# Will this change to a Trainium2 kernel pass its check?

The kernel runs 3 model parts in a row (falcon3, mt5d, qwen306) on the 8 cores of one Trainium2 chip. It is written with Tile and Bass and kept as a source tree under src/, which a build step joins into one file. The check builds it, runs it in the instruction-level simulator with the race detector on, and compares the outputs with a reference. The source before the change passes.

## The change

~~~diff
--- a/src/common/exchange.py
+++ b/src/common/exchange.py
@@ -30,7 +30,11 @@
         cc, out = self.cc, self.env.sb[dst][:]
         self.hear(word)
         inc = cc.remote_dma_broadcast_einops(out, src, remote_sem=data, **{how: pattern})
-        cc.wait_inc(data, inc, acquire=[out])
+        if name in ("mix1", "x11", "first"):
+            for k in range(8):
+                cc.wait_inc(data, 2, block_collective=True, acquire=[out] if k == 7 else [])
+        else:
+            cc.wait_inc(data, inc, acquire=[out])
     def collect(self, name, src):
         dst, word, data = self.live.pop(name)
         self.env.lend(src)
~~~

## Review

The diff replaces one wait of inc on data by eight waits of 2 for the names mix1, x11 and first in src/common/exchange.py. This look, taken from the hunk, asks where data, word, pattern and how are set, and which other methods wait on or increment data.

~~~text
$ cat -n src/common/exchange.py | sed -n '1,70p'
1	from concourse import mybir
2	from concourse.replica_groups import get_cc_xor_peer_info
3	from src.common.arena import F32
4	GROUPS = [list(range(8))]
5	ARMS = 128
6	class Exchanges:
7	    def __init__(self, env, cc, declared):
8	        self.env, self.cc, self.declared, self.taken, self.live = env, cc, declared, 0, {}
9	    def sem(self):
10	        self.taken += 1
11	        return self.cc.sems[self.taken - 1]
12	    def open(self, pairs):
13	        outs = [self.env.sb[dst][:] for _, dst in pairs]
14	        new = [out for out, (_, dst) in zip(outs, pairs) if dst not in self.declared]
15	        word = []
16	        if any(dst not in self.declared for _, dst in pairs):
17	            sem = self.sem()
18	            self.cc.shared_outs = (*self.cc.shared_outs, *new)
19	            signal = self.cc.remote_sem_update_broadcast(sem, release=new)
20	            word.append((sem, signal.ins.remote_sem_inc()))
21	        for name, dst in pairs:
22	            self.live[name] = (dst, word, self.sem())
23	    def hear(self, word):
24	        if word:
25	            self.cc.wait_inc(*word.pop(), block_collective=True, acquire=[self.env.sb["words"][:]])
26	    def send(self, name, src, how, pattern):
27	        dst, word, data = self.live.pop(name)
28	        self.env.lend(src)
29	        self.env.weaver.carries[dst] = name
30	        cc, out = self.cc, self.env.sb[dst][:]
31	        self.hear(word)
32	        inc = cc.remote_dma_broadcast_einops(out, src, remote_sem=data, **{how: pattern})
33	        cc.wait_inc(data, inc, acquire=[out])
34	    def collect(self, name, src):
35	        dst, word, data = self.live.pop(name)
36	        self.env.lend(src)
37	        cc, out, arrivals = self.cc, self.env.sb[dst][:], 0
38	        self.hear(word)
39	        self.env.nc.gpsimd.tensor_copy(out[:, 0], src)
40	        for rank in range(1, 8):
41	            arrivals += get_cc_xor_peer_info(rank, rank).peer_dma_mask.bit_count()
42	        for arm in self.env.tc.SwitchCoreId([mybir.EngineType.Pool], n=ARMS):
43	            rank = arm.logical % 8
44	            if rank == 0:
45	                cc.wait_inc(data, arrivals, acquire=[out])
46	            else:
47	                to = get_cc_xor_peer_info(arm.logical, rank)
48	                cc.remote_dma(
49	                    out[:, rank], src, remote_sem=data, pid=to.peer_pid, routing_id=to.peer_routing_id,
50	                    dma_engine_mask=to.peer_dma_mask,
51	                )
52	def open(env, *pairs):
53	    env.exchanges.open(pairs)
54	def clear(env, dst):
55	    env.nc.gpsimd.memset(env.sb[dst][:], 0.0)
56	def gather(env, name, src):
57	    env.exchanges.send(name, src, "repeat", "R p f -> S p R f")
58	def collect(env, name, src):
59	    env.exchanges.collect(name, src)
60	def spread(env, name, src):
61	    env.exchanges.send(name, src, "rearrange", "R p (S f) -> S p R f")
62	def sum8(env, recv, rows, cols, bank, name="sum"):
63	    ps = env.ps.tile([rows, cols], F32, bank, name)
64	    for r in range(8):
65	        env.nc.tensor.matmul(ps[:], lhsT=env.sb["ident"][0:rows, 0:rows], rhs=recv[:, r, :], start=r == 0, stop=r == 7)
66	    return ps
~~~

Lines 12 to 22 give each name its own sem as data. In line 33 send waits for the returned inc, the diff for 2 eight times. Line 26 gives send the parameters how and pattern, which line 32 passes to the broadcast. The next look reads line 1 of src/main.py, from which the build joins the tree.

~~~text
$ cat -n src/main.py | sed -n '1,1p'
1	from src import schedule
~~~

Line 1 of src/main.py imports schedule and does not place wait_inc. This grep, from lines 32 and 33, asks where the library defines wait_inc and remote_dma_broadcast_einops, and where block_collective is treated.

~~~text
$ grep -rnE 'def (wait_inc|remote_dma_broadcast_einops|remote_dma|remote_sem_inc|remote_sem_update_broadcast|get_cc_xor_peer_info)\b|block_collective' lib/concourse
(library or docs, not printed)
~~~

The grep pointed to lib/concourse/tile.py, wait_inc at line 727 and block_collective at 746, 771 and 802. This read asks what a wait with block_collective holds and what an ordinary wait executes.

~~~text
$ cat -n lib/concourse/tile.py | sed -n '727,806p'
(library or docs, not printed)
~~~

This grep, from the names mix1, x11 and first in the diff, asks which calls in src/ carry them and which calls open, gather, spread and collect exchanges.

~~~text
$ grep -rnE 'exchange|gather\(|spread\(|collect\(|"mix1"|"x11"|"first"' src
src/schedule.py:1:from src.common import consts, env as environment, exchange, gains
src/schedule.py:24:    exchange.open(env, ("first", "m_firstall"), *parts[0], *parts[1], ("m0_s", "m_mixall0_s"))
src/schedule.py:35:        env.stream.open("first")
src/schedule.py:46:        exchange.clear(env, f"f_y0all_{b.name}")
src/schedule.py:48:    exchange.open(env, *pairs)
src/schedule.py:50:    exchange.open(env, ("q0", "q_recv0"), ("q1", "q_recv1"), ("m2_w", "m_yall_w"), ("m3_w", "m_y1all_w"))
src/schedule.py:66:        ("spread", output.spread(env, (a, b), ("sent:m0_w", "sent:m1_s"))),
src/qwen306/blocks.py:2:from src.common import exchange, gains
src/qwen306/blocks.py:4:from src.common.exchange import sum8
src/qwen306/blocks.py:19:    exchange.gather(env, "q0", sb["q_send0"][:].rearrange("p k b -> p (k b)"))
src/qwen306/blocks.py:53:    exchange.gather(env, "q1", sb["q_send1"][:].rearrange("p k b -> p (k b)"))
src/qwen306/tasks.py:2:from src.common import exchange, gains
src/qwen306/tasks.py:3:from src.common.exchange import sum8
src/common/env.py:3:from src.common.exchange import GROUPS, Exchanges
src/common/env.py:31:        self.exchanges = Exchanges(self, cc, declared)
src/common/env.py:33:        return [said for _, _, said in self.weaver.log], self.exchanges.taken
src/common/exchange.py:34:    def collect(self, name, src):
src/common/exchange.py:53:    env.exchanges.open(pairs)
src/common/exchange.py:56:def gather(env, name, src):
src/common/exchange.py:57:    env.exchanges.send(name, src, "repeat", "R p f -> S p R f")
src/common/exchange.py:58:def collect(env, name, src):
src/common/exchange.py:59:    env.exchanges.collect(name, src)
src/common/exchange.py:60:def spread(env, name, src):
src/common/exchange.py:61:    env.exchanges.send(name, src, "rearrange", "R p (S f) -> S p R f")
src/mt5d/plan.py:75:            env.stream.add(f"{buf}{i}", v[:, :, env.ds(at * n, n)], ("first", "last")[i])
src/mt5d/plan.py:77:        env.stream.add(f"m_wd{i}", v[:, env.ds(at * 2, 2), :], ("first", "last")[i])
src/mt5d/attention.py:2:from src.common import exchange, gains
src/mt5d/attention.py:97:    exchange.gather(env, f"m{i}_{b.name}", out[:].rearrange("p m t -> p (m t)"))
src/mt5d/ffn.py:2:from src.common import exchange
src/mt5d/ffn.py:54:        exchange.spread(env, f"m2_{s}", sb[f"m_y_{s}"][:].rearrange("p r f -> p (r f)"))
src/mt5d/ffn.py:56:        exchange.gather(env, f"m2_{s}", sb[f"m_y_{s}"][:].rearrange("p r k -> p (r k)"))
src/mt5d/ffn.py:75:    exchange.gather(env, f"m3_{s}", sb[f"m_y1n_{s}"][:])
src/mt5d/tasks.py:2:from src.common import exchange, gains
src/mt5d/tasks.py:3:from src.common.exchange import sum8
src/mt5d/tasks.py:12:    exchange.gather(env, "first", out[:])
src/mt5d/tasks.py:13:    env.weaver.signal("first", 8.0)
src/mt5d/tasks.py:20:    exchange.spread(env, name, out[:].rearrange("p r f -> p (r f)"))
src/mt5d/tasks.py:28:    exchange.gather(env, f"got:{name}", sb[f"m_{name}own"][:].rearrange("p k t -> p (k t)"))
src/mt5d/tasks.py:57:    yield "first"
src/falcon3/output.py:1:from src.common import exchange
(50 lines in all)
~~~

tile.py 727 to 806 showed that a wait on a semaphore that is not a kept one executes nothing by itself without block_collective; with it, the wait executes on Pool and holds the later sends, signals and waits of this collective. The group deadlocks if a held send belongs to the awaited set, or if some peer's counted send depends on a held one. "first" is sent in src/mt5d/tasks.py line 12. This look asks which pairs, in which order, src/schedule.py opens for mix1 and x11.

~~~text
$ cat -n src/schedule.py | sed -n '1,80p'
1	from src.common import consts, env as environment, exchange, gains
2	from src.falcon3 import config as f
3	from src.falcon3 import ffn, output
4	from src.falcon3 import plan as f_plan
5	from src.falcon3 import tasks as f_tasks
6	from src.mt5d import config as m
7	from src.mt5d import memory, prepare
8	from src.mt5d import plan as m_plan
9	from src.mt5d import tasks as m_tasks
10	from src.qwen306 import cache
11	from src.qwen306 import plan as q_plan
12	from src.qwen306 import tasks as q_tasks
13	WARM = (24.0, 52.0)
14	DECLARED = ("f_mixall0", "f_mixall1", "f_xall0", "f_xall1")
15	def all_bufs():
16	    return consts.bufs() + gains.bufs() + f_plan.bufs() + m_plan.bufs() + q_plan.bufs()
17	def early(env):
18	    for b in m.BLOCKS.values():
19	        prepare.mask(env, b)
20	    cache.prepare(env)
21	def first_block(env):
22	    yield "hidden_a"
23	    parts = [((name, f"m_{name}all"), (f"got:{name}", f"m_{name}got")) for name, _ in m.PARTS]
24	    exchange.open(env, ("first", "m_firstall"), *parts[0], *parts[1], ("m0_s", "m_mixall0_s"))
25	    def send(env):
26	        m_tasks.send_first(env)
27	        m_tasks.send_part(env, 0)
28	    yield from ffn.down_part(env, f.BLOCKS[0], 0, send)
29	def second_block(env):
30	    def send(env):
31	        m_tasks.send_part(env, 1)
32	        env.stream.note("f_wg00_3", "f_wu00_3", "f_wg01", "f_wu01", "f_xall1")
33	        m_plan.ffn_loads(env)
34	        env.stream.wait_sent("m_rest")
35	        env.stream.open("first")
36	    yield from ffn.down_part(env, f.BLOCKS[1], 0, send)
37	def keys(env):
38	    yield "sent:m0_s"
39	    yield "loaded:q_kn0"
40	    cache.rope_matrix(env)
41	    yield from cache.keys(env, (2, 5))
42	def opens(env):
43	    yield "sent:m0_s"
44	    pairs = [("m0_w", "m_mixall0_w"), ("m1_s", "m_mixall1_s"), ("m1_w", "m_mixall1_w"), ("m2_s", "m_yall_s")]
45	    for b in f.BLOCKS:
46	        exchange.clear(env, f"f_y0all_{b.name}")
47	        pairs += [(f"y0s_{b.name}", f"f_yall_{b.name}"), (f"y0g_{b.name}", f"f_y0all_{b.name}")]
48	    exchange.open(env, *pairs)
49	    yield "sent:m1_s"
50	    exchange.open(env, ("q0", "q_recv0"), ("q1", "q_recv1"), ("m2_w", "m_yall_w"), ("m3_w", "m_y1all_w"))
51	def bursts(env):
52	    for i, (event, source) in enumerate((("m0_s", "m_mix0_s"), ("m1_s", "m_mix1_s"), ("m2_s", "m_y_s"), ("q0", "q_send0"))):
53	        yield f"sent:{event}"
54	        env.stream.wait_sent(source)
55	        env.stream.open("last" if i == 3 else f"burst{i}")
56	def play(env):
57	    m_plan.window_loads(env)
58	    f_plan.loads(env)
59	    m_plan.loads(env)
60	    q_plan.loads(env)
61	    a, b = f.BLOCKS
62	    env.weaver.run([
63	        ("front", f_tasks.front(env, early)),
64	        ("opens", opens(env)),
65	        ("loads", bursts(env)),
66	        ("spread", output.spread(env, (a, b), ("sent:m0_w", "sent:m1_s"))),
67	        ("project0", f_tasks.project(env, 0)),
68	        ("hidden_a", ffn.hidden_part(env, a, 0)),
69	        ("project1", f_tasks.project(env, 1)),
70	        ("hidden_b", ffn.hidden_part(env, b, 0)),
71	        ("hidden_a2", ffn.hidden_part(env, a, 1)),
72	        ("hidden_b2", ffn.hidden_part(env, b, 1)),
73	        ("down_a", first_block(env)),
74	        ("down_b", second_block(env)),
75	        ("most", m_tasks.add_part(env, 0, 5)),
76	        ("rest", m_tasks.add_part(env, 1, 5)),
77	        ("short", m_tasks.short(env, (6, 7, 6))),
78	        ("qwen306", q_tasks.chain(env, 6)),
79	        ("whole", m_tasks.block(env, m.BLOCKS["w"], (0, 3, 1))),
80	        ("keys", keys(env)),
~~~

Line 24 opens first, while DECLARED in line 14 holds f_mixall1 and f_xall1; the names mix1 and x11 did not show in these lines. This grep, from those buffers, asks in src/ where they are opened, sent, read and built from names.

~~~text
$ grep -rnE 'f_mixall|f_xall|mix\{|"x1|x1\{|x\{|exchange\.(open|spread|gather|collect)|cc\.|DECLARED|m_firstall|f"mix|\(f"mix' src
src/schedule.py:14:DECLARED = ("f_mixall0", "f_mixall1", "f_xall0", "f_xall1")
src/schedule.py:24:    exchange.open(env, ("first", "m_firstall"), *parts[0], *parts[1], ("m0_s", "m_mixall0_s"))
src/schedule.py:32:        env.stream.note("f_wg00_3", "f_wu00_3", "f_wg01", "f_wu01", "f_xall1")
src/schedule.py:48:    exchange.open(env, *pairs)
src/schedule.py:50:    exchange.open(env, ("q0", "q_recv0"), ("q1", "q_recv1"), ("m2_w", "m_yall_w"), ("m3_w", "m_y1all_w"))
src/schedule.py:92:        environment.perform(tc, ins, outs, all_bufs(), DECLARED, play)
src/qwen306/blocks.py:19:    exchange.gather(env, "q0", sb["q_send0"][:].rearrange("p k b -> p (k b)"))
src/qwen306/blocks.py:53:    exchange.gather(env, "q1", sb["q_send1"][:].rearrange("p k b -> p (k b)"))
src/common/exchange.py:11:        return self.cc.sems[self.taken - 1]
src/common/exchange.py:18:            self.cc.shared_outs = (*self.cc.shared_outs, *new)
src/common/exchange.py:19:            signal = self.cc.remote_sem_update_broadcast(sem, release=new)
src/common/exchange.py:25:            self.cc.wait_inc(*word.pop(), block_collective=True, acquire=[self.env.sb["words"][:]])
src/common/exchange.py:32:        inc = cc.remote_dma_broadcast_einops(out, src, remote_sem=data, **{how: pattern})
src/common/exchange.py:33:        cc.wait_inc(data, inc, acquire=[out])
src/common/exchange.py:45:                cc.wait_inc(data, arrivals, acquire=[out])
src/common/exchange.py:48:                cc.remote_dma(
src/mt5d/plan.py:11:        Buf("m_firstall", [128, 8, c.K * 16], BF16),
src/mt5d/plan.py:55:            out += [Buf(f"m_mix{i}_{s}", [128, 2, w], BF16), Buf(f"m_mixall{i}_{s}", [128, 8, 2 * w], BF16)]
src/mt5d/attention.py:90:    out = sb[f"m_mix{i}_{b.name}"]
src/mt5d/attention.py:97:    exchange.gather(env, f"m{i}_{b.name}", out[:].rearrange("p m t -> p (m t)"))
src/mt5d/ffn.py:54:        exchange.spread(env, f"m2_{s}", sb[f"m_y_{s}"][:].rearrange("p r f -> p (r f)"))
src/mt5d/ffn.py:56:        exchange.gather(env, f"m2_{s}", sb[f"m_y_{s}"][:].rearrange("p r k -> p (r k)"))
src/mt5d/ffn.py:75:    exchange.gather(env, f"m3_{s}", sb[f"m_y1n_{s}"][:])
src/mt5d/tasks.py:12:    exchange.gather(env, "first", out[:])
src/mt5d/tasks.py:20:    exchange.spread(env, name, out[:].rearrange("p r f -> p (r f)"))
src/mt5d/tasks.py:28:    exchange.gather(env, f"got:{name}", sb[f"m_{name}own"][:].rearrange("p k t -> p (k t)"))
src/mt5d/tasks.py:58:    total = sum8(env, sb["m_firstall"], 128, 96, banks[0], "x0")
src/falcon3/output.py:10:        exchange.spread(env, f"y0s_{b.name}", env.sb[f"f_y_{b.name}"][:].rearrange("p r f -> p (r f)"))
src/falcon3/output.py:23:            exchange.collect(env, f"y0g_{b.name}", own[:])
src/falcon3/plan.py:24:        out.append(Buf(f"f_x{i}", [128, c.D // 2], BF16))
src/falcon3/plan.py:37:            Buf(f"f_mix{h}", [128, 256], BF16),
src/falcon3/plan.py:38:            Buf(f"f_mixall{h}", [128, 8, 256], BF16),
src/falcon3/plan.py:42:            Buf(f"f_xall{h}", [128, 8, c.SEND], BF16),
src/falcon3/plan.py:87:        env.stream.issue(f"f_x{i}", part, env.nc.scalar if i % 2 else env.nc.sync)
src/falcon3/attention.py:24:    nc.scalar.copy(sb[f"f_mix{h}"][:], mix[:].rearrange("p e t -> p (e t)"))
src/falcon3/attention.py:25:    exchange.gather(env, f"mix{h}", sb[f"f_mix{h}"][:])
src/falcon3/attention.py:26:    env.weaver.signal(f"mix{h}", 9.0)
src/falcon3/ffn.py:12:    nc.vector.tensor_reduce(ss[:, 0:1], sb[f"f_xall{h}"][:, :, 2 * c.H : c.SEND], AX.XY, ALU.add)
src/falcon3/ffn.py:25:    x = [sb[f"f_xall{b.half}"][:, k // 2, k % 2 * c.H : (k % 2 + 1) * c.H] for k in range(c.KT)]
src/falcon3/ffn.py:72:        yield f"x1{b.half}"
(48 lines in all)
~~~

The grep showed mix{h} sent in src/falcon3/attention.py line 25 from f_mix{h}; the send of x11 did not show. The first grep pointed to lib/concourse/tile.py 952 for the broadcast. This look asks what inc it returns, for comparison with eight times 2.

~~~text
$ cat -n lib/concourse/tile.py | sed -n '1020,1099p'
(library or docs, not printed)
~~~

Lines 1020 to 1099 belong to corewise and table transfers and did not show what the broadcast returns; that question stays open. Eight waits of 2 stop at partial counts that several senders could meet. This grep asks what docs/ says of such waits and the race detector.

~~~text
$ grep -rnE '[Ss]emaphore race|sem_race|partial (count|sum|total)|wait_inc.*(several|part|each|twice|split|sum)|intermediate (count|value)|different increments|16 (per|increments|arriv)|which (sender|peer|increment)|any (of the|order).*(increment|arriv|send)' docs
(library or docs, not printed)
~~~

docs/trainium-docs/engines/05-dma-engines.md line 152 speaks of the up to 16 engines of a single DMA whose semaphore gains 16: only the full 16 shows that all its data landed, and with two DMAs in flight on one semaphore a wait can pass early. It gives no rule for increments from peer cores. Whether the detector reports it stays open. This grep asks where lib/concourse speaks of racing or partial remote waits.

~~~text
$ grep -rnE '([Ss]emaphore|\bsem\b).{0,50}\brac(e|es|y|ing)\b|\brac(e|es|ing)\b.{0,60}([Ss]emaphore|wait|increment)|(peer|sender|increment)s?.{0,60}(partial|intermediate|below the total|short of)|sum of (the )?(its |the )?(inc|wait)' lib/concourse
(library or docs, not printed)
~~~

Those matches did not state a rule for remote waits at partial counts; the question stays open. bass_core_rust.pyi is the stub file that the first grep named for wait_inc and the broadcast. This grep asks what that stub says of races, ambiguous counts and wait order.

~~~text
$ grep -rnE '[Rr]ace|[Rr]acy|ambig|partial|intermediate|sem_total|returns? the.*inc|semaphore.*order' lib/concourse/bass_core_rust.pyi
(library or docs, not printed)
~~~

The question of the broadcast's return value is also open. tile.py line 952 defines remote_dma_broadcast_einops, as the first grep of the library showed. This read asks what count the broadcast returns and what it says of waits that cover part of it.

~~~text
$ cat -n lib/concourse/tile.py | sed -n '952,1018p'
(library or docs, not printed)
~~~

tile.py line 1009 returns remote_sem_inc() of the trigger, but its number did not show; the stub grep showed detect_race_conditions on by default and no rule for partial waits. Both questions stay open. The hazards are partial counts, the total of 16, Pool blocking, and acquisition. The open question for the run is whether waits below the full count are reported.

## Verdict

1. The change: for mix1, x11 and first, line 33 of src/common/exchange.py, one wait for inc, becomes eight Pool waits of 2 each; only the last acquires out.
2. Before: tile.py 745 to 746 and 802 make the old wait a marker that executes nothing; readers of out wait for the whole inc.
3. Foreign increments: line 22 gives each name its own semaphore, so no other exchange of this file increments it. This is closed within exchange.py.
4. Total: 8 times 2 is 16. Line 1009 of tile.py returns remote_sem_inc(), whose number was not read. That inc is 16 is likely, but open. A smaller inc would block for ever, a larger one would free readers early.
5. Blocking: by tile.py 746 to 749 and 771 to 773 the executed wait holds this collective's later sends on Pool. Line 32 puts the own send before the waits, so no awaited send of this name is held by them. Whether a peer needs a later send first depends on the common trace order and was not fully followed; open, likely harmless.
6. Acquisition: if inc is 16, the last wait likely covers all arrivals.
7. Weightiest: the first seven waits stop below the full count. The broadcast addresses cores 0 to 7 (line 988), so increments from different senders, which nothing read here orders, can meet each of them. 05-dma-engines.md line 152 says of the engines of a single DMA that an intermediate value does not tell which bytes have landed; that the same holds between senders is an inference. The detector's rule was not read; it likely reports this as a semaphore race.

Forecast: semaphore race.

## The check

~~~text
tile_stack_falcon3_mt5d_qwen306.py: 39 modules, 2094 lines
E   concourse.bass_interp.WorkerRaceCondition: Worker process crashed during simulation: 1 (exit code 1), 2 (exit code 1), 4 (exit code 1), 5 (exit code 1), 6 (exit code 1), 7 (exit code 1), 8 (exit code 1)
E   Worker 1 raised bass_rust.SemaphoreRace: Pool (I-640) waits for semaphore $128 collective_2_88 >= 2, which can be met by core 0 (I-635) (incremented it to 2) and also by core 5 (I-635) (incremented it to 6): on hardware the wait may pass after either.
E   (The other workers' errors are in this exception's `raised`, and on stderr.)
1 failed
~~~

## Finding the cause

The run answered that partial waits are reported: Pool I-640 waits for 2 on collective_2_88, which core 0 or core 5 can meet. This look, from the hunk, asks how the changed send reads now and whether the returned inc is still at hand for one full wait.

~~~text
$ cat -n src/common/exchange.py | sed -n '26,38p'
26	    def send(self, name, src, how, pattern):
27	        dst, word, data = self.live.pop(name)
28	        self.env.lend(src)
29	        self.env.weaver.carries[dst] = name
30	        cc, out = self.cc, self.env.sb[dst][:]
31	        self.hear(word)
32	        inc = cc.remote_dma_broadcast_einops(out, src, remote_sem=data, **{how: pattern})
33	        if name in ("mix1", "x11", "first"):
34	            for k in range(8):
35	                cc.wait_inc(data, 2, block_collective=True, acquire=[out] if k == 7 else [])
36	        else:
37	            cc.wait_inc(data, inc, acquire=[out])
38	    def collect(self, name, src):
~~~

The lines answered that inc from line 32 is still in scope at line 35 and unused there. Line 35 sets the partial counts. This patch asks whether one blocking wait for the full inc, in place of eight waits of 2, passes the check.

SemaphoreRace on worker 1, core 0: Pool instruction I-640 waits for collective_2_88 to reach 2. The message says that the increment of core 0, which took the semaphore to 2, can meet it, and also that of core 5, which took it to 6. Lines 34 and 35 of src/common/exchange.py, brought in by the change, issue waits of 2 on data with block_collective=True, so the first stops at 2. Line 32 sends from all cores on that one semaphore, and nothing orders the increments of different senders, so a count below the total does not say who has arrived. Waiting once for inc, the value line 32 returns, leaves no lower count to stop at, and keeps the executed Pool wait for mix1, x11 and first.

~~~diff
--- a/src/common/exchange.py
+++ b/src/common/exchange.py
@@ -31,8 +31,7 @@
         self.hear(word)
         inc = cc.remote_dma_broadcast_einops(out, src, remote_sem=data, **{how: pattern})
         if name in ("mix1", "x11", "first"):
-            for k in range(8):
-                cc.wait_inc(data, 2, block_collective=True, acquire=[out] if k == 7 else [])
+            cc.wait_inc(data, inc, block_collective=True, acquire=[out])
         else:
             cc.wait_inc(data, inc, acquire=[out])
     def collect(self, name, src):
~~~

The check likely passes: the wait at the full count needs the increment of every sender, so no sender's increment alone can meet it early. What stays less certain is whether holding later Pool sends behind mix1, x11 and first blocks the build or the run; the own send precedes each wait.

~~~text
tile_stack_falcon3_mt5d_qwen306.py: 39 modules, 2093 lines
Relative error of output 0 in the simulator: 4.513e-03
Relative error of output 1 in the simulator: 7.278e-03
Relative error of output 2 in the simulator: 6.958e-03
1 passed
~~~

## Why

The change made send in src/common/exchange.py wait on data eight times for 2, each with block_collective=True, for mix1, x11 and first. The run raised SemaphoreRace: Pool I-640 waits for collective_2_88 >= 2, which core 0 (to 2) and also core 5 (to 6) can meet, so passing it does not tell whose increment arrived. The message does not say which name the semaphore served. With one executed wait for inc the check passed; that patch replaced all eight waits at once, so the runs do not test each partial count. To carry away: in these runs, executed waits for 2 at a time on a semaphore that several cores increment failed, while the source before the change and the version that passed wait on data once in send, for the inc that the broadcast returned.

Read before the verdict: src/common/exchange.py:1-70, src/main.py:1-1, lib/concourse/tile.py:727-806, src/schedule.py:1-80, lib/concourse/tile.py:1020-1099, lib/concourse/tile.py:952-1018.
